# Will this change to a Trainium2 kernel pass its check?

The kernel runs 3 model parts in a row (unet, mamba780, pythia1b) on the 8 cores of one Trainium2 chip. It is written with Tile and Bass and kept as a source tree under src/, which a build step joins into one file. The check builds it, runs it in the instruction-level simulator with the race detector on, and compares the outputs with a reference. The source before the change passes.

## The change

~~~diff
--- a/src/mamba/config.py
+++ b/src/mamba/config.py
@@ -9,7 +9,7 @@
     "mamba780_a_log": (SPEC,),
     "mamba780_skip": (SPEC,),
 }
-GA, GO, TV, TP = 0, 12, 15, 27
+GA, TV, TP, PARAM_ROWS = 0, 12, 24, 32
 ORDER = (2, 0, 1)
 PG, Z, DT, U, WO, END = 34, 40, 46, 52, 58, 59
 
--- a/src/mamba/plan.py
+++ b/src/mamba/plan.py
@@ -20,6 +20,7 @@
     ("sqb", 40960, (128, 10, 384), BF16, M_PRE, M_PRE),
     ("dup", D, (128, 384), BF16, M_PRE, M_PRE),
     ("dg", 0, (128, 20, 128), BF16, M_PRE, M_PROJ),
+    ("gob", 50912, (128, 3), BF16, U_IN, P_AT),
     ("mrows", 50560, (128, 128), BF16, U_IN, M_PRE),
     ("pm", S, (128, 36), F32, M_PRE, P_AT),
     ("rst", S + 160, (128, 3), F32, M_PRE, M_PROJ),
--- a/src/mamba/prenorm.py
+++ b/src/mamba/prenorm.py
@@ -1,6 +1,6 @@
 from src.common import params
 from src.common.kit import ACT, ALU
-from src.mamba.config import EPS, GA, TP, TV
+from src.mamba.config import EPS, GA, PARAM_ROWS, TP, TV
 from src.mamba.weights import PARAM_LOADS
 def setup(kit, n):
     nc, m, s = kit.nc, kit.m, kit.s
@@ -8,7 +8,7 @@
     nc.tensor.wait_ge(s.par[2], 16 * PARAM_LOADS)
     nc.tensor.wait_ge(s.act, n.act)
     nc.tensor.wait_ge(s.dve, n.dve)
-    params.turn(kit, m["mrows"][0:35], kit.psb(7)[:, 0:35]).then_inc(s.pe)
+    params.turn(kit, m["mrows"][0:PARAM_ROWS], kit.psb(7)[:, 0:PARAM_ROWS]).then_inc(s.pe)
     nc.scalar.wait_ge(s.par[2], 16 * PARAM_LOADS)
     nc.scalar.activation(m["aneg"], m["alog"], ACT.Exp).then_inc(s.act)
     for ap, value in ((m["wts"], 1.0), (m["wts"][:, 0:1], 2.0), (m["wts"][0:96, 1:2], 2.0), (m["wts"][0:16, 8:10], 2.0)):
@@ -16,7 +16,7 @@
             v.wait_ge(s.dve, n.dve + 1)
         v.memset(ap, value).then_inc(s.dve)
     v.wait_ge(s.pe, n.pe + 1)
-    v.tensor_copy(m["pm"][:, 0:35], kit.psb(7)[:, 0:35]).then_inc(s.dve)
+    v.tensor_copy(m["pm"][:, 0:PARAM_ROWS], kit.psb(7)[:, 0:PARAM_ROWS]).then_inc(s.dve)
     v.wait_ge(s.act, n.act + 1)
     v.tensor_scalar_mul(m["aneg"], m["aneg"], -1.0).then_inc(s.dve)
     v.wait_ge(s.dve, n.dve + 5)
--- a/src/mamba/ssd.py
+++ b/src/mamba/ssd.py
@@ -2,7 +2,7 @@
 from src.common.arena import F32
 from src.common.kit import ACT, ALU
 from src.mamba import proj
-from src.mamba.config import GO, ORDER
+from src.mamba.config import ORDER
 LANE = {2: 3, 0: 4, 1: 2}
 INSIDE, BEFORE, DECAY, TURNED = (0, 5, 0), (3, None, 3), (None, (1, 2), (1, 2)), (4, 4, 7)
 def wide(col):
@@ -76,12 +76,12 @@
     pe.wait_ge(s.dve, n.dve)
     ps = kit.psb(TURNED[i])
     for k in range(3):
-        mm = pe.transpose(ps[:, 128 * k : 128 * k + 128], m["yb"][:, 128 * k : 128 * k + 128], m["identb"])
+        mm = pe.transpose(ps[:, 128 * k : 128 * k + 128], m["yb"][:, k::3], m["identb"])
     mm.then_inc(s.pe)
     v.wait_ge(s.pe, n.pe + 1)
     for k in range(3):
         part = slice(128 * k, 128 * k + 128)
-        v.tensor_scalar_mul(ys[:, part], ps[:, part], m["pm"][:, GO + k : GO + k + 1]).then_inc(s.dve)
+        v.tensor_scalar_mul(ys[:, part], ps[:, part], m["gob"][:, k : k + 1]).then_inc(s.dve)
     g.wait_ge(s.credit[1], 32)
     g.wait_ge(s.act, n.act + 1)
     g.wait_ge(s.dve, n.dve + 3)
--- a/src/mamba/weights.py
+++ b/src/mamba/weights.py
@@ -1,6 +1,6 @@
 from concourse import bass
 from src.common import stream
-from src.mamba.config import GA, GO, PG, TP, TV
+from src.mamba.config import GA, PG, TP, TV
 def by_tiles(dst, src):
     head = src[0:1280].rearrange("(r x) c -> r x c", x=160)
     yield dst[:, 0:8], head[:, 0:128].rearrange("r x c -> x r c")
@@ -19,23 +19,22 @@
         (m["mu"], u[:, bass.ds(core * 384, 384)]),
     ):
         at = stream.issue(kit, at, by_tiles(dst, src))
-    return stream.issue(kit, at, [(m["mwo"], stream.rows(ins["mamba780_w_o"]))])
-PARAM_LOADS = 6 + 8 + 1 + 3
+    wo = ins["mamba780_w_o"].rearrange("(r p k) c -> p r (k c)", p=128, k=3)
+    return stream.issue(kit, at, [(m["mwo"].rearrange("p (r k) c -> p r (k c)", k=3), wo)])
+PARAM_LOADS = 6 + 2 + 4
 def params(kit):
     nc, m, ins = kit.nc, kit.m, kit.ins
-    core, rows = kit.core["sync"], m["mrows"]
+    core, rows = nc.scalar.partition_id(), m["mrows"]
     g, taps = ins["mamba780_g_a"], ins["mamba780_taps"]
     head = g[0:1280].rearrange("(r x) -> r x", x=160)
-    flat = lambda vec: vec.rearrange("(t k) -> t k", k=128)
     loads = [(rows[GA : GA + 8], head[:, 0:128])]
     loads += [(rows[GA + 8 + a : GA + 9 + a], head[:, 128 + 16 * a : 144 + 16 * a].unsqueeze(0)) for a in range(2)]
     loads += [(rows[GA + 10 : GA + 11], g[1280:1408].unsqueeze(0))]
     loads += [(rows[GA + 11 : GA + 12, 0:96], g[1440:1536].unsqueeze(0)), (rows[GA + 11 : GA + 12, 96:128], g[1408:1440].unsqueeze(0))]
-    loads += [(rows[GO : GO + 3], flat(ins["mamba780_g_o"]))]
-    for j in range(4):
-        loads += [(rows[TV + 3 * j : TV + 3 * j + 3], flat(taps[j, bass.ds(core * 384, 384)]))]
-        loads += [(rows[TP + 2 * j : TP + 2 * j + 2], flat(taps[j, 3072:3328]))]
+    loads += [(rows[TV : TV + 12], taps[:, bass.ds(core * 384, 384)].rearrange("j (t k) -> j t k", k=128))]
+    loads += [(rows[TP : TP + 8], taps[:, 3072:3328].rearrange("j (t k) -> j t k", k=128))]
+    loads += [(m["gob"], ins["mamba780_g_o"].rearrange("(p k) -> p k", k=3))]
     loads += [(m[dst], ins["mamba780_" + n].partition_broadcast(128)) for dst, n in (("dtb", "dt_bias"), ("alog", "a_log"), ("skp", "skip"))]
     for dst, src in loads:
-        nc.sync.dma_start(out=dst, in_=src).then_inc(kit.s.par[2], 16)
+        nc.scalar.dma_start(out=dst, in_=src).then_inc(kit.s.par[2], 16)
 
--- a/src/pythia/attn.py
+++ b/src/pythia/attn.py
@@ -4,17 +4,21 @@
 def project(kit, n, ready):
     nc, m, s = kit.nc, kit.m, kit.s
     v, pe = nc.vector, nc.tensor
-    halves = ((kit.ps[5], 0, 512), (kit.ps[6][:, 0:256], 512, 768))
+    outs = (("pq", kit.ps[5][:, 0:256]), ("pk", kit.ps[5][:, 256:512]), ("pv", kit.ps[6][:, 0:256]))
     for load in range(QKV, QKV + 3):
         pe.wait_ge(s.ring[load % 8], 16 * (load // 8 + 1))
     pe.wait_ge(s.par[4], 16 * PARAM_LOADS)
     for t in range(16):
         pe.wait_ge(s.dve, ready - 15 + t)
         g = slice(32 * (t % 4), 32 * (t % 4) + 32)
-        for ps, a, b in halves:
-            pe.matmul(ps[g], m["hA"][:, t], m["pqkv"][:, t, a:b], start=t < 4, stop=t >= 12 and t % 4 != 0)
-    for ps, a, b in halves:
-        mm = pe.matmul(ps[0:32], m["ones"][0:1, 0:32], m["brow"][:, a:b], start=False, stop=True)
+        for i, (w, ps) in enumerate(outs):
+            if w != "pk":
+                pe.matmul(ps[g], m["hA"][:, t], m[w][:, t], start=t < 4, stop=False, skip_group_check=True)
+            else:
+                pe.matmul(ps[g], m["hA"][:, t], m[w][:, t], start=False, stop=False, skip_group_check=True)
+    for i, (w, ps) in enumerate(outs):
+        row = m["brow"][:, 256 * i : 256 * i + 256]
+        mm = pe.matmul(ps[0:32], m["ones"][0:1, 0:32], row, start=False, stop=True, skip_group_check=True)
     mm.then_inc(s.pe)
     qk = kit.ps[5].rearrange("p (i e) -> p i e", i=2)
     lo, hi = qk[:, :, 0:32], qk[:, :, 32:64]
@@ -52,7 +56,7 @@
     for b in range(24):
         t = FIRST + b
         for e in range(2):
-            pe.matmul(out[:, t : t + 1], m["KT"][:, b, e], m["qT"][:, e, t : t + 1], start=e == 0, stop=e == 1)
+            pe.matmul(out[:, t : t + 1], m["KT"][:, e, 128 * b : 128 * b + 128], m["qT"][:, e, t : t + 1], start=e == 0, stop=e == 1)
     pe.wait_ge(s.dve, dve)
     for e in range(2):
         mm = pe.matmul(kit.ps[6][0:32, 256:257], m["prod"][:, e], m["onesf"][:, 0:1], start=e == 0, stop=e == 1)
--- a/src/pythia/cache.py
+++ b/src/pythia/cache.py
@@ -1,21 +1,21 @@
 from src.pythia.config import K
 def turn(kit, n, groups, banks):
     nc, m, s = kit.nc, kit.m, kit.s
-    flat = m["KT"].rearrange("p b e r -> p (b e r)")
     nc.tensor.wait_ge(s.ring[K % 8], 16 * (K // 8 + 1))
     nc.tensor.wait_ge(s.act, n.act)
     nc.tensor.wait_ge(s.dve, n.dve)
     for i, group in enumerate(groups):
         ps = kit.psb(banks[i % 2])
+        e, j = divmod(8 * group, 24)
         if i >= 2:
             nc.tensor.wait_ge(*((s.dve, n.dve + i // 2) if i % 2 else (s.act, n.act + i // 2)))
         for k in range(8):
-            b, e = divmod(8 * group + k, 2)
-            mm = nc.tensor.transpose(ps[:, 128 * k : 128 * k + 128], m["pK"][:, b, 128 * e : 128 * e + 128], m["identb"])
+            mm = nc.tensor.transpose(ps[:, 128 * k : 128 * k + 128], m["pK"][:, j + k, 128 * e : 128 * e + 128], m["identb"])
         mm.then_inc(s.pe)
         engine = nc.vector if i % 2 else nc.scalar
         engine.wait_ge(s.pe, n.pe + i + 1)
-        out = flat[:, 1024 * group : 1024 * group + 1024]
+        out = m["KT"][:, e].rearrange("q (p j) -> q j p", j=24)[:, j : j + 8]
+        ps = ps.rearrange("q (j p) -> q j p", j=8)
         (nc.vector.tensor_copy(out, ps).then_inc(s.dve) if i % 2 else nc.scalar.copy(out, ps).then_inc(s.act))
     k = len(groups)
     return n._replace(pe=n.pe + k, act=n.act + (k + 1) // 2, dve=n.dve + k // 2)
--- a/src/pythia/ffn.py
+++ b/src/pythia/ffn.py
@@ -23,7 +23,7 @@
     nc.tensor.wait_ge(s.act, act)
     nc.tensor.wait_ge(s.dve, dve)
     for k in range(8):
-        mm = nc.tensor.matmul(ps[:, 32 * k : 32 * k + 32], m["upS"][:, 128 * k : 128 * k + 128], m["sel4b"], start=True, stop=True)
+        mm = nc.tensor.matmul(ps[:, 32 * k : 32 * k + 32], m["upS"][:, k::8], m["sel4b"], start=True, stop=True)
     mm.then_inc(s.pe)
     bias = m["pp"][:, BU : BU + 8].unsqueeze(2).to_broadcast([128, 8, 32])
     nc.vector.wait_ge(s.pe, n.pe + 1)
@@ -58,10 +58,10 @@
         engine = (nc.vector, nc.scalar)[k % 2]
         engine.wait_ge(s.pe, n.pe + 1)
         (nc.scalar.copy(out, kit.ps[bank]).then_inc(s.act) if k % 2 else nc.vector.tensor_copy(out, kit.ps[bank]).then_inc(s.dve))
+    pe.wait_ge(s.act, n.act + 2)
+    pe.wait_ge(s.dve, n.dve + 2)
     for c in range(16):
-        if c % 4 == 0:
-            pe.wait_ge(*((s.act, n.act + c // 8 + 1) if c // 4 % 2 else (s.dve, n.dve + c // 8 + 1)))
-        mm = pe.matmul(kit.ps[4][:, 32 * c : 32 * c + 32], m["dsb"][:, 128 * c : 128 * c + 128], m["sel4b"], start=True, stop=True)
+        mm = pe.matmul(kit.ps[4][:, 32 * c : 32 * c + 32], m["dsb"][:, c::16], m["sel4b"], start=True, stop=True)
     mm.then_inc(s.pe)
     nc.vector.wait_ge(s.pe, n.pe + 2)
     nc.vector.tensor_copy(m["part"], kit.ps[4].rearrange("p (c t) -> p c t", c=16)[:, :, FIRST:]).then_inc(s.dve)
--- a/src/pythia/final.py
+++ b/src/pythia/final.py
@@ -8,8 +8,7 @@
     g.wait_ge(s.dve, n.dve)
     exchange.send(kit, 0, m["GP"], m["part"].rearrange("p c t -> p (c t)"))
     ps = kit.ps[5][:, 0:384].rearrange("p (c t) -> p c t", c=16)
-    for lo, hi in ((0, 12), (12, 16)):
-        pe.matmul(ps[:, lo:hi], m["identb"], m["xs"][:, lo % 12 : lo % 12 + hi - lo, FIRST:], start=lo == 0, stop=False)
+    pe.matmul(ps, m["identb"], m["xs"][:, :, FIRST:], start=True, stop=False)
     pe.wait_ge(s.recv[0], 128)
     for r in range(8):
         mm = pe.matmul(kit.ps[5][:, 0:384], m["identb"], m["GP"][:, r], start=False, stop=r == 7)
@@ -22,8 +21,9 @@
             mm = pe.transpose(kit.psb((6, 0)[half])[0:24, 128 * k : 128 * k + 128], m["fin"][:, 8 * half + k], m["identb"])
         mm.then_inc(s.pe)
     v.wait_ge(s.pe, n.pe + 2)
-    v.tensor_copy(m["orow"][:, 0:1024], kit.psb(6)[0:24]).then_inc(s.dve)
+    dealt = m["orow"].rearrange("q (p t) -> q t p", t=16)
+    v.tensor_copy(dealt[:, 0:8], kit.psb(6)[0:24].rearrange("q (t p) -> q t p", t=8)).then_inc(s.dve)
     nc.scalar.wait_ge(s.pe, n.pe + 3)
-    nc.scalar.copy(m["orow"][:, 1024:2048], kit.psb(0)[0:24]).then_inc(s.act)
+    nc.scalar.copy(dealt[:, 8:16], kit.psb(0)[0:24].rearrange("q (t p) -> q t p", t=8)).then_inc(s.act)
     return n._replace(pe=n.pe + 3, act=n.act + 1, dve=n.dve + 2, sent=n.sent + 16)
 
--- a/src/pythia/norm.py
+++ b/src/pythia/norm.py
@@ -1,30 +1,24 @@
-from src.common import params
 from src.common.kit import ALU
 from src.pythia.config import BA, BD, BM, BO, EPS, GA, GM
 from src.pythia.weights import PARAM_LOADS
 R = slice(96, 128)
-def setup(kit, n, bank):
+def setup(kit, n):
     nc, m, s = kit.nc, kit.m, kit.s
-    nc.tensor.wait_ge(s.par[4], 16 * PARAM_LOADS)
-    nc.tensor.wait_ge(s.dve, n.dve)
-    nc.tensor.wait_ge(s.act, n.act)
-    params.turn(kit, m["prows"][0:104], kit.psb(bank)[:, 0:104]).then_inc(s.pe)
-    nc.vector.wait_ge(s.pe, n.pe + 1)
-    nc.vector.tensor_copy(m["pp"][:, 0:104], kit.psb(bank)[:, 0:104]).then_inc(s.dve)
-    nc.vector.wait_ge(s.dve, n.dve + 1)
+    nc.vector.wait_ge(s.par[4], 16 * PARAM_LOADS)
     nc.vector.tensor_tensor(m["bsum"], m["pp"][:, BO : BO + 16], m["pp"][:, BD : BD + 16], ALU.add).then_inc(s.dve)
-    return n._replace(pe=n.pe + 1, dve=n.dve + 2)
+    return n._replace(dve=n.dve + 1)
 def run(kit, n):
     nc, m, s = kit.nc, kit.m, kit.s
     v, pe = nc.vector, nc.tensor
     x, st = m["Z2"].rearrange("p r c -> p (r c)")[R], m["lst"][R]
     for engine in (v, pe):
         engine.wait_ge(s.recv[5], 64)
-    raw = kit.psb(3)[:, 0:384]
+    raw = kit.psb(3)[:, 0:512]
     pe.wait_ge(s.dve, n.dve)
     pe.wait_ge(s.act, n.act)
-    for t in range(12):
-        mm = pe.transpose(raw[:, 32 * t : 32 * t + 32], x[:, 128 * t : 128 * t + 128], m["identb"][R, R])
+    for t in range(16):
+        pe.transpose(raw[0:96, 32 * t : 32 * t + 32], x[:, t::16], m["identb"][R, R])
+        mm = pe.transpose(raw[96:128, 32 * t : 32 * t + 32], x[:, t:512:16], m["identb"][R, R])
     mm.then_inc(s.pe)
     nc.scalar.wait_ge(s.pe, n.pe + 1)
     nc.scalar.copy(m["xs"], raw.rearrange("p (t k) -> p t k", k=32)).then_inc(s.act)
@@ -49,13 +43,13 @@
     mm.then_inc(s.pe)
     v.wait_ge(s.act, n.act + 1)
     v.wait_ge(s.pe, n.pe + 2)
-    v.tensor_tensor(m["xh"], m["xs"], rows[:, 0:1].to_broadcast([128, 12, 32]), ALU.subtract).then_inc(s.dve)
+    v.tensor_tensor(m["xh"], m["xs"], rows[:, 0:1].to_broadcast([128, 16, 32]), ALU.subtract).then_inc(s.dve)
     v.wait_ge(s.dve, n.dve + 7)
-    v.tensor_tensor(m["xh"], m["xh"], rows[:, 1:2].to_broadcast([128, 12, 32]), ALU.mult).then_inc(s.dve)
+    v.tensor_tensor(m["xh"], m["xh"], rows[:, 1:2].to_broadcast([128, 16, 32]), ALU.mult).then_inc(s.dve)
     v.wait_ge(s.dve, n.dve + 8)
     for name, gain, shift in (("hA", GA, BA), ("hM", GM, BM)):
         for t in range(16):
             g, b = (m["pp"][:, i + t : i + t + 1] for i in (gain, shift))
-            v.tensor_scalar(m[name][:, t], m["xh"][:, t % 12], g, b, ALU.mult, ALU.add).then_inc(s.dve)
+            v.tensor_scalar(m[name][:, t], m["xh"][:, t], g, b, ALU.mult, ALU.add).then_inc(s.dve)
     return n._replace(pe=n.pe + 2, act=n.act + 1, dve=n.dve + 40, pool=n.pool + 1)
 
--- a/src/pythia/plan.py
+++ b/src/pythia/plan.py
@@ -4,20 +4,21 @@
 ROWS = [
     ("pK", 86144, (128, 24, 256), BF16, U_IN, U_O),
     ("pV", 98432, (128, 24, 256), BF16, U_IN, P_AT),
-    ("pqkv", 110720, (128, 16, 768), BF16, U_IN, P_QKV),
+    ("pq", 110720, (128, 16, 256), BF16, U_IN, P_QKV),
+    ("pk", 118912, (128, 16, 256), BF16, U_IN, P_QKV),
+    ("pv", 127104, (128, 16, 256), BF16, U_IN, P_QKV),
     ("pup", 135296, (128, 16, 1024), BF16, U_IN, P_FF),
-    ("KT", 15360, (128, 24, 2, 128), BF16, U_O, P_AT),
+    ("KT", 15360, (128, 2, 3072), BF16, U_O, P_AT),
     ("pwo", 86144, (128, 2, 2048), BF16, M_SSD, P_FF),
     ("pdB", 94336, (128, 1, 2048), BF16, M_SSD, P_FF),
     ("pdA", 51200, (128, 2, 2048), BF16, M_SSD, P_FF),
     ("pdC", 60608, (128, 2, 2048), BF16, M_SSD, P_FF),
     ("pdD", 110720, (128, 3, 2048), BF16, P_AT, P_FF),
-    ("prows", C, (128, 128), BF16, U_IN, P_LN),
     ("brow", C + 256, (1, 768), BF16, U_IN, P_QKV),
     ("cs", C + 1792, (128, 2, 32), BF16, U_IN, P_QKV),
-    ("pp", C + 1920, (128, 112), F32, U_O, P_END),
-    ("xh", 3072, (128, 12, 32), F32, P_LN, P_LN),
-    ("xs", 192704, (128, 12, 32), BF16, P_LN, P_END),
+    ("pp", C + 1920, (128, 104), BF16, U_IN, P_END),
+    ("xh", 3072, (128, 16, 32), F32, P_LN, P_LN),
+    ("xs", 39936, (128, 16, 32), BF16, P_LN, P_END),
     ("hA", 68800, (128, 16, 32), BF16, P_LN, P_QKV),
     ("hM", 69824, (128, 16, 32), BF16, P_LN, P_FF),
     ("lst", 211968, (128, 32), F32, P_LN, P_LN),
@@ -26,10 +27,10 @@
     ("qT", 4608, (128, 2, 32), BF16, P_QKV, P_AT),
     ("s32", 4736, (128, 32), F32, P_QKV, P_AT),
     ("prod", 4864, (128, 2, 32), F32, P_QKV, P_AT),
-    ("qkvT", 39936, (128, 6, 32), F32, P_QKV, P_AT),
-    ("pTb", 40704, (128, 32), BF16, P_AT, P_AT),
-    ("mixT", 40768, (128, 2, 32), BF16, P_AT, P_FF),
-    ("sx", 40896, (32, 8), F32, P_AT, P_AT),
+    ("qkvT", 192704, (128, 6, 32), F32, P_QKV, P_AT),
+    ("pTb", 71392, (128, 32), BF16, P_AT, P_AT),
+    ("mixT", 71456, (128, 2, 32), BF16, P_AT, P_FF),
+    ("sx", 71584, (32, 8), F32, P_AT, P_AT),
     ("sall", 70848, (32, 132), F32, P_AT, P_AT),
     ("pr", 68800, (32, 132), F32, P_AT, P_AT),
     ("upS", T, (128, 1024), BF16, P_QKV, P_FF),
--- a/src/pythia/weights.py
+++ b/src/pythia/weights.py
@@ -1,28 +1,30 @@
-from src.common import params, stream
+from src.common import stream
 from src.pythia.config import PARAMS, QKV
 def cache(kit, name, at):
     src = kit.ins["pythia1b_" + {"pK": "k_past", "pV": "v_past"}[name]]
-    return stream.issue(kit, at, [(kit.m[name], src.rearrange("b one r e -> r (b one) e"))])
+    src = src.rearrange("b one r e -> (b one r) e").rearrange("(p j) e -> p j e", p=128) if name == "pK" else src.rearrange("b one r e -> r (b one) e")
+    return stream.issue(kit, at, [(kit.m[name], src)])
+def dealt(tensor):
+    return tensor.rearrange("(p t) c -> p t c", p=128)
 def first(kit):
     m, ins = kit.m, kit.ins
-    loads = [(m["pqkv"][:, :, 256 * i : 256 * i + 256], stream.rows(ins["pythia1b_w_" + n])) for i, n in enumerate("qkv")]
-    at = stream.issue(kit, QKV, loads)
-    src = stream.rows(ins["pythia1b_w_up"])
+    at = stream.issue(kit, QKV, [(m["p" + n], dealt(ins["pythia1b_w_" + n])) for n in "qkv"])
+    src = dealt(ins["pythia1b_w_up"])
     return stream.issue(kit, at, [(m["pup"][:, 4 * i : 4 * i + 4], src[:, 4 * i : 4 * i + 4]) for i in range(4)])
 def rest(kit, name, at):
     m, ins = kit.m, kit.ins
-    down = stream.rows(ins["pythia1b_w_down"])
+    down = dealt(ins["pythia1b_w_down"])
     src = {"pwo": stream.rows(ins["pythia1b_w_o"]), "pdA": down[:, 0:2], "pdB": down[:, 2:3], "pdC": down[:, 3:5], "pdD": down[:, 5:8]}
     return stream.issue(kit, at, [(m[name], src[name])])
 PARAM_LOADS = len(PARAMS) + 5
 def parameters(kit):
     nc, m, ins = kit.nc, kit.m, kit.ins
-    q, sem, at = nc.sync, kit.s.par[4], 0
+    loads, at = [], 0
     for name, k in PARAMS:
-        params.load_rows(kit, q, sem, m["prows"], at, ins["pythia1b_" + name])
+        loads.append((m["pp"][:, at : at + k], ins["pythia1b_" + name].rearrange("(p t) -> p t", t=k)))
         at += k
-    for i, name in enumerate("qkv"):
-        q.dma_start(out=m["brow"][:, 256 * i : 256 * i + 256], in_=ins["pythia1b_b_" + name].unsqueeze(0)).then_inc(sem, 16)
-    for i, name in enumerate(("cos", "sin")):
-        q.dma_start(out=m["cs"][:, i], in_=ins["pythia1b_" + name].rearrange("a k -> (a k)").partition_broadcast(128)).then_inc(sem, 16)
+    loads += [(m["brow"][:, 256 * i : 256 * i + 256], ins["pythia1b_b_" + n].unsqueeze(0)) for i, n in enumerate("qkv")]
+    loads += [(m["cs"][:, i], ins["pythia1b_" + n].rearrange("a k -> (a k)").partition_broadcast(128)) for i, n in enumerate(("cos", "sin"))]
+    for dst, src in loads:
+        nc.scalar.dma_start(out=dst, in_=src).then_inc(kit.s.par[4], 16)
 
--- a/src/schedule.py
+++ b/src/schedule.py
@@ -16,11 +16,9 @@
     recv = kit.s.recv
     weights.convs(kit)
     weights.projections(kit)
-    mamba_weights.params(kit)
     stream.hold(kit, recv[2], 64)
     pythia_weights.cache(kit, "pK", K)
     pythia_weights.cache(kit, "pV", V)
-    pythia_weights.parameters(kit)
     stream.hold(kit, recv[2], 112)
     mamba_weights.run(kit)
     stream.hold(kit, recv[5], 48)
@@ -28,7 +26,7 @@
 def unet(kit, n):
     n = consts.build(kit, n)
     early_loads(kit)
-    n = intake.run(kit, n)
+    n = intake.run(kit, n, (mamba_weights.params, pythia_weights.parameters))
     n = conv.first(kit, n)
     n = conv.second(kit, n)
     n = attn.run(kit, n)
@@ -49,7 +47,7 @@
     with kit.tc.tile_critical(name="all", done=done):
         n = unet(kit, N())
         turned = n.pe
-        n = norm.setup(kit, n, 4)
+        n = norm.setup(kit, n)
         n = prenorm.setup(kit, n)
         pe.warm(kit, 1, 20)
         n = block.project(kit, n)
--- a/src/unet/intake.py
+++ b/src/unet/intake.py
@@ -54,10 +54,12 @@
     g.tensor_copy(m["po"][:, :, 0:1], mine[:, :, bass.ds(core, 1)]).then_inc(s.pool)
     g.tensor_copy(m["po"][:, :, 1:2], mine[:, :, bass.ds(core // 4 + 8, 1)]).then_inc(s.pool)
     return n._replace(pe=n.pe + 1, dve=n.dve + 1, pool=n.pool + 2)
-def run(kit, n):
+def run(kit, n, loads):
     nc, m, s = kit.nc, kit.m, kit.s
     g = nc.gpsimd
     n = own(kit, n)
+    for load in loads:
+        load(kit)
     n = parameters(kit, n)
     nc.tensor.wait_ge(s.pool, consts.GROUPS)
     n = groupnorm.affine(kit, n, m["pc"][:, G1], m["pc"][:, B1], m["aff"][:, 0], kit.ps[7][:, 256:264], EPS, 1)
~~~

## Review

The change moves tiles xs, qkvT, pTb, mixT and sx, adds gob at 50912, and moves parameter loads to the scalar queue. What are the constants S, C, D and V and the mamba rows?

~~~text
$ cat -n src/mamba/plan.py | sed -n '1,80p'
1	from src.common.arena import BF16, F32, M_OUT, M_PRE, M_PROJ, M_SSD, P_AT, P_END, U_IN, U_O
2	D = 168064
3	S = 5120
4	V = 69824
5	C = 209312
6	ROWS = [
7	    ("mz", 51200, (128, 12, 392), BF16, U_IN, M_PROJ),
8	    ("mu", 60608, (128, 12, 384), BF16, U_IN, M_PROJ),
9	    ("mpg", V, (128, 12, 256), BF16, U_IN, M_PROJ),
10	    ("mwo", 76928, (128, 24, 192), BF16, U_IN, M_OUT),
11	    ("G0", 30720, (128, 10, 512), BF16, U_O, M_SSD),
12	    ("y0n", D, (128, 4, 1536), BF16, M_SSD, P_END),
13	    ("xg", D + 12288, (128, 12, 384), BF16, M_PRE, M_PROJ),
14	    ("up", D + 21504, (128, 5, 388), BF16, M_PROJ, M_PROJ),
15	    ("uS", D + 25408, (128, 5, 384), BF16, M_PROJ, P_AT),
16	    ("sz", D + 29248, (128, 3, 384), BF16, M_PROJ, P_AT),
17	    ("rbc", D + 31552, (128, 384), F32, M_PRE, M_PROJ),
18	    ("t1", D + 33088, (128, 384), F32, M_SSD, P_AT),
19	    ("yb", D + 34624, (128, 384), BF16, M_SSD, P_AT),
20	    ("sqb", 40960, (128, 10, 384), BF16, M_PRE, M_PRE),
21	    ("dup", D, (128, 384), BF16, M_PRE, M_PRE),
22	    ("dg", 0, (128, 20, 128), BF16, M_PRE, M_PROJ),
23	    ("mrows", 50560, (128, 128), BF16, U_IN, M_PRE),
24	    ("pm", S, (128, 36), F32, M_PRE, P_AT),
25	    ("rst", S + 160, (128, 3), F32, M_PRE, M_PROJ),
26	    ("mrs", S + 192, (128, 3, 2), F32, M_OUT, P_AT),
27	    ("dtb", 50816, (128, 6), BF16, U_IN, M_PROJ),
28	    ("alog", 50848, (128, 6), BF16, U_IN, M_PROJ),
29	    ("skp", 50880, (128, 6), BF16, U_IN, P_AT),
30	    ("aneg", S + 320, (128, 6), F32, M_PRE, M_PROJ),
31	    ("wts", S + 352, (128, 10), BF16, M_PRE, M_PRE),
32	    ("dx", S + 384, (128, 3, 6), F32, M_PROJ, M_PROJ),
33	    ("dl", S + 480, (128, 3, 6), F32, M_PROJ, M_PROJ),
34	    ("dt", S + 576, (128, 3, 6), F32, M_PROJ, P_AT),
35	    ("dA", S + 672, (128, 3, 6), F32, M_PROJ, M_SSD),
36	    ("lr", S + 768, (128, 3, 6), F32, M_PROJ, M_SSD),
37	    ("nlr", S + 864, (128, 3, 6), F32, M_PROJ, P_AT),
38	    ("elr", S + 960, (128, 3, 6), F32, M_PROJ, P_AT),
39	    ("dte", S + 1056, (128, 3, 6), F32, M_PROJ, M_SSD),
40	    ("ec", S + 1152, (128, 3, 6), F32, M_PROJ, P_AT),
41	    ("dAb", C, (128, 2, 18), BF16, M_PROJ, P_AT),
42	    ("trib", C + 96, (128, 128), BF16, U_IN, P_AT),
43	    ("vT", S + 1312, (128, 3, 384), BF16, M_PROJ, P_AT),
44	    ("vdt", S + 3616, (128, 3, 384), BF16, M_PROJ, P_AT),
45	    ("vs", S + 5920, (128, 3, 384), BF16, M_PROJ, P_AT),
46	    ("fd", S + 8224, (128, 6, 128), BF16, M_PROJ, P_AT),
47	    ("lk", 47136, (128, 2, 6, 128), BF16, M_PROJ, P_AT),
48	    ("vde", V, (128, 2, 384), BF16, M_SSD, M_SSD),
49	    ("pn", V + 1536, (128, 2, 128), BF16, M_SSD, M_SSD),
50	    ("gT", V + 2048, (128, 3, 128), BF16, M_SSD, P_AT),
51	    ("H", V + 2816, (128, 2, 384), BF16, M_SSD, P_AT),
52	    ("ys", V + 4352, (128, 3, 400), BF16, M_SSD, P_AT),
53	    ("Y2", 40960, (128, 8, 386), BF16, M_PROJ, M_OUT),
54	    ("Y0", D + 12288, (128, 8, 386), BF16, M_SSD, P_AT),
55	    ("Y1", D + 18464, (128, 8, 386), BF16, M_SSD, P_AT),
56	    ("xres", C + 352, (128, 3, 192), BF16, M_SSD, P_AT),
57	    ("yo", C + 1504, (128, 3, 192), BF16, M_SSD, P_AT),
58	    ("Z2", 27648, (128, 8, 192), BF16, M_OUT, P_END),
59	    ("Z0", 30720, (128, 8, 192), BF16, M_OUT, P_END),
60	    ("Z1", 0, (128, 8, 192), BF16, M_OUT, P_END),
61	]
~~~

The lines showed the mamba rows with byte offsets, phase of birth and phase of death; mrows is at 50560 and skp at 50880 with 6 BF16 columns, so the new gob at 50912 follows it. The pythia plan moves xs, qkvT, pTb, mixT and sx. Which tiles does src/pythia/plan.py place, at which offsets and between which phases?

~~~text
$ cat -n src/pythia/plan.py | sed -n '1,80p'
1	from src.common.arena import BF16, F32, M_SSD, P_AT, P_END, P_FF, P_LN, P_QKV, U_IN, U_O
2	C = 206848
3	T = 40960
4	ROWS = [
5	    ("pK", 86144, (128, 24, 256), BF16, U_IN, U_O),
6	    ("pV", 98432, (128, 24, 256), BF16, U_IN, P_AT),
7	    ("pqkv", 110720, (128, 16, 768), BF16, U_IN, P_QKV),
8	    ("pup", 135296, (128, 16, 1024), BF16, U_IN, P_FF),
9	    ("KT", 15360, (128, 24, 2, 128), BF16, U_O, P_AT),
10	    ("pwo", 86144, (128, 2, 2048), BF16, M_SSD, P_FF),
11	    ("pdB", 94336, (128, 1, 2048), BF16, M_SSD, P_FF),
12	    ("pdA", 51200, (128, 2, 2048), BF16, M_SSD, P_FF),
13	    ("pdC", 60608, (128, 2, 2048), BF16, M_SSD, P_FF),
14	    ("pdD", 110720, (128, 3, 2048), BF16, P_AT, P_FF),
15	    ("prows", C, (128, 128), BF16, U_IN, P_LN),
16	    ("brow", C + 256, (1, 768), BF16, U_IN, P_QKV),
17	    ("cs", C + 1792, (128, 2, 32), BF16, U_IN, P_QKV),
18	    ("pp", C + 1920, (128, 112), F32, U_O, P_END),
19	    ("xh", 3072, (128, 12, 32), F32, P_LN, P_LN),
20	    ("xs", 192704, (128, 12, 32), BF16, P_LN, P_END),
21	    ("hA", 68800, (128, 16, 32), BF16, P_LN, P_QKV),
22	    ("hM", 69824, (128, 16, 32), BF16, P_LN, P_FF),
23	    ("lst", 211968, (128, 32), F32, P_LN, P_LN),
24	    ("qkvp", 199616, (128, 3, 256), BF16, P_QKV, P_QKV),
25	    ("rt", 59392, (128, 4, 2, 32), F32, P_QKV, P_QKV),
26	    ("qT", 4608, (128, 2, 32), BF16, P_QKV, P_AT),
27	    ("s32", 4736, (128, 32), F32, P_QKV, P_AT),
28	    ("prod", 4864, (128, 2, 32), F32, P_QKV, P_AT),
29	    ("qkvT", 39936, (128, 6, 32), F32, P_QKV, P_AT),
30	    ("pTb", 40704, (128, 32), BF16, P_AT, P_AT),
31	    ("mixT", 40768, (128, 2, 32), BF16, P_AT, P_FF),
32	    ("sx", 40896, (32, 8), F32, P_AT, P_AT),
33	    ("sall", 70848, (32, 132), F32, P_AT, P_AT),
34	    ("pr", 68800, (32, 132), F32, P_AT, P_AT),
35	    ("upS", T, (128, 1024), BF16, P_QKV, P_FF),
36	    ("dsb", T + 2048, (128, 2048), BF16, P_FF, P_FF),
37	    ("pre", 3072, (128, 8, 32), F32, P_AT, P_FF),
38	    ("hid", 4096, (128, 8, 32), BF16, P_AT, P_FF),
39	    ("part", 59392, (128, 16, 24), BF16, P_END, P_END),
40	    ("fin", 3072, (128, 16, 24), BF16, P_END, P_END),
41	    ("orow", T, (24, 2048), BF16, P_END, P_END),
42	    ("bsum", C + 2368, (128, 16), F32, U_O, P_END),
43	    ("GP", 33792, (128, 8, 384), BF16, P_LN, P_END),
44	]
~~~

Those lines gave offsets and phases. Hazards: xs, qkvT, pTb, mixT, sx or gob sharing bytes; BF16 gob and pp columns as scalar operands; DMA shape of taps; par[2] and par[4] counts; norm.setup without TensorE waits; open accumulation groups in attn.project; interleaved KT writes. In which order does schedule.py run the parts?

~~~text
$ cat -n src/schedule.py | sed -n '1,80p'
1	from src.common import consts, exchange, pe, stream
2	from src.common.kit import N
3	from src.mamba import block, handover, out, prenorm, proj
4	from src.mamba import plan as mamba_plan
5	from src.mamba import weights as mamba_weights
6	from src.pythia import block as pythia_block
7	from src.pythia import cache, norm
8	from src.pythia import plan as pythia_plan
9	from src.pythia import weights as pythia_weights
10	from src.pythia.config import END, K, OUT, V
11	from src.unet import attn, conv, intake, output, weights
12	from src.unet import plan as unet_plan
13	GRANTS = 8
14	ROWS = [*consts.ROWS, *unet_plan.ROWS, *mamba_plan.ROWS, *pythia_plan.ROWS]
15	def early_loads(kit):
16	    recv = kit.s.recv
17	    weights.convs(kit)
18	    weights.projections(kit)
19	    mamba_weights.params(kit)
20	    stream.hold(kit, recv[2], 64)
21	    pythia_weights.cache(kit, "pK", K)
22	    pythia_weights.cache(kit, "pV", V)
23	    pythia_weights.parameters(kit)
24	    stream.hold(kit, recv[2], 112)
25	    mamba_weights.run(kit)
26	    stream.hold(kit, recv[5], 48)
27	    pythia_weights.first(kit)
28	def unet(kit, n):
29	    n = consts.build(kit, n)
30	    early_loads(kit)
31	    n = intake.run(kit, n)
32	    n = conv.first(kit, n)
33	    n = conv.second(kit, n)
34	    n = attn.run(kit, n)
35	    n = cache.turn(kit, n, range(3), (2, 6))
36	    n = output.run(kit, n)
37	    return cache.turn(kit, n, range(3, 6), (2, 6))
38	def settle(kit, n):
39	    g, s = kit.nc.gpsimd, kit.s
40	    for lane, count in ((6, 64), (5, 64), (7, 16), (0, 128)):
41	        g.wait_ge(s.recv[lane], count)
42	    g.wait_ge(s.sent, n.sent)
43	    g.wait_ge(s.gone, 16 * GRANTS)
44	    for i in range(8):
45	        g.wait_ge(s.ring[i], 16 * ((END - 1 - i) // 8 + 1))
46	    g.sem_inc(s.settled, 1)
47	def run(kit):
48	    s, m, done = kit.s, kit.m, {}
49	    with kit.tc.tile_critical(name="all", done=done):
50	        n = unet(kit, N())
51	        turned = n.pe
52	        n = norm.setup(kit, n, 4)
53	        n = prenorm.setup(kit, n)
54	        pe.warm(kit, 1, 20)
55	        n = block.project(kit, n)
56	        stream.hold(kit, s.pe, turned)
57	        at = pythia_weights.rest(kit, "pwo", OUT)
58	        at = pythia_weights.rest(kit, "pdB", at)
59	        for name, group in (("pdA", 8), ("pdC", 17)):
60	            stream.hold(kit, s.pe, n.pe - proj.PE_END + group)
61	            at = pythia_weights.rest(kit, name, at)
62	        n = block.scan(kit, n)
63	        values = n.pool - 4
64	        rows = n
65	        n, qkv = pythia_block.project(kit, n)
66	        stream.hold(kit, s.pe, qkv.pe)
67	        pythia_weights.rest(kit, "pdD", at)
68	        n = pythia_block.attend(kit, n, qkv, values)
69	        settle(kit, n)
70	        done[s.act, rows.act] = [m["y0n"]]
71	        done[s.pool, rows.pool] = [m["y0n"]]
72	        done[s.act, n.act] = done[s.dve, n.dve] = [m["orow"]]
73	        done[s.pool, n.pool] = []
74	        done[s.settled, 1] = [ap for name, ap in m.items() if name not in ("y0n", "orow")] + kit.ps
75	    handover.store(kit)
76	    for b in range(3):
77	        out.store(kit, b)
78	    kit.nc.sync.dma_start(out=kit.outs[2], in_=m["orow"])
~~~

schedule.py runs norm.setup after the second cache.turn, and turned, set at line 51, is the count that the hold at line 56 awaits before the pwo load at line 57. The change does not touch that hold. How does src/common/arena.py check rows for overlap, and which phases are ordered how?

~~~text
$ cat -n src/common/arena.py | sed -n '1,40p'
1	from concourse import mybir
2	F32, BF16 = mybir.dt.float32, mybir.dt.bfloat16
3	BASE, TOTAL = 16512, 212800
4	SIZE = {F32: 4, BF16: 2}
5	(U_IN, U_C1, U_C2, U_QKV, U_AT, U_O, M_PRE, M_PROJ, M_SSD, M_OUT, P_LN, P_QKV, P_AT, P_FF, P_END) = range(15)
6	def nbytes(shape, dtype):
7	    n = SIZE[dtype]
8	    for d in shape[1:]:
9	        n *= d
10	    return -(-n // 32) * 32
11	def check(rows):
12	    for i, (name, off, shape, dtype, first, last) in enumerate(rows):
13	        end = off + nbytes(shape, dtype)
14	        assert off % 32 == 0 and end <= TOTAL, (name, off, end)
15	        for other, o, s, d, f, l in rows[:i]:
16	            apart = o >= end or off >= o + nbytes(s, d) or f > last or first > l
17	            assert apart and other != name, f"{name} meets {other}"
18	def place(nc, rows):
19	    check(rows)
20	    nc.alloc_sbuf_tensor("arena", [128, TOTAL], mybir.dt.uint8)
21	    return {n: nc.alloc_sbuf_tensor_at(n, list(s), d, offset=BASE + o)[:] for n, o, s, d, _, _ in rows}
22	def banks(nc):
23	    return [nc.alloc_psum_tensor(f"bank{i}", [128, 512], F32)[:] for i in range(8)]
~~~

The check asserts on shared bytes within inclusive phase ranges. The larger xh spans 3072 to 5120 and so reaches the bytes of qT 4608, s32 4736 and prod 4864, with different phases. Which engine writes qT, s32 and prod, and after which waits?

~~~text
$ cat -n src/pythia/attn.py | sed -n '1,80p'
1	from src.common.kit import ACT, ALU, AX
2	from src.pythia.config import FIRST, QKV, V
3	from src.pythia.weights import PARAM_LOADS
4	def project(kit, n, ready):
5	    nc, m, s = kit.nc, kit.m, kit.s
6	    v, pe = nc.vector, nc.tensor
7	    halves = ((kit.ps[5], 0, 512), (kit.ps[6][:, 0:256], 512, 768))
8	    for load in range(QKV, QKV + 3):
9	        pe.wait_ge(s.ring[load % 8], 16 * (load // 8 + 1))
10	    pe.wait_ge(s.par[4], 16 * PARAM_LOADS)
11	    for t in range(16):
12	        pe.wait_ge(s.dve, ready - 15 + t)
13	        g = slice(32 * (t % 4), 32 * (t % 4) + 32)
14	        for ps, a, b in halves:
15	            pe.matmul(ps[g], m["hA"][:, t], m["pqkv"][:, t, a:b], start=t < 4, stop=t >= 12 and t % 4 != 0)
16	    for ps, a, b in halves:
17	        mm = pe.matmul(ps[0:32], m["ones"][0:1, 0:32], m["brow"][:, a:b], start=False, stop=True)
18	    mm.then_inc(s.pe)
19	    qk = kit.ps[5].rearrange("p (i e) -> p i e", i=2)
20	    lo, hi = qk[:, :, 0:32], qk[:, :, 32:64]
21	    cos, sin = (m["cs"][:, i : i + 1].to_broadcast([128, 2, 32]) for i in range(2))
22	    v.wait_ge(s.pe, n.pe + 1)
23	    for i, (a, b) in enumerate(((lo, cos), (hi, sin), (hi, cos), (lo, sin))):
24	        v.tensor_tensor(m["rt"][:, i], a, b, ALU.mult).then_inc(s.dve)
25	    v.tensor_copy(m["qkvp"][:, 0:2, 64:256], qk[:, :, 64:256]).then_inc(s.dve)
26	    v.wait_ge(s.dve, n.dve + 4)
27	    v.tensor_tensor(m["qkvp"][:, 0:2, 0:32], m["rt"][:, 0], m["rt"][:, 1], ALU.subtract).then_inc(s.dve)
28	    v.tensor_tensor(m["qkvp"][:, 0:2, 32:64], m["rt"][:, 2], m["rt"][:, 3], ALU.add).then_inc(s.dve)
29	    nc.scalar.wait_ge(s.pe, n.pe + 1)
30	    nc.scalar.copy(m["qkvp"][:, 2], kit.ps[6][:, 0:256]).then_inc(s.act)
31	    return n._replace(pe=n.pe + 1, act=n.act + 1, dve=n.dve + 7)
32	def combine(kit, n, act, dve):
33	    nc, m, s = kit.nc, kit.m, kit.s
34	    v = nc.vector
35	    flat, ps = m["qkvp"].rearrange("p k e -> p (k e)"), kit.ps[4][:, 0:192]
36	    nc.tensor.wait_ge(s.act, act)
37	    nc.tensor.wait_ge(s.dve, dve)
38	    for i in range(6):
39	        mm = nc.tensor.matmul(ps[:, 32 * i : 32 * i + 32], flat[:, 128 * i : 128 * i + 128], m["sel4b"], start=True, stop=True)
40	    mm.then_inc(s.pe)
41	    v.wait_ge(s.pe, n.pe + 1)
42	    v.tensor_copy(m["qT"], ps[:, 0:64].rearrange("p (e t) -> p e t", e=2)).then_inc(s.dve)
43	    v.tensor_copy(m["qkvT"].rearrange("p k t -> p (k t)"), ps).then_inc(s.dve)
44	    v.memset(m["s32"], 0.0).then_inc(s.dve)
45	    v.wait_ge(s.dve, n.dve + 2)
46	    v.tensor_tensor(m["prod"], m["qkvT"][:, 0:2], m["qkvT"][:, 2:4], ALU.mult).then_inc(s.dve)
47	    return n._replace(pe=n.pe + 1, dve=n.dve + 4)
48	def scores(kit, n, dve):
49	    nc, m, s = kit.nc, kit.m, kit.s
50	    pe, out = nc.tensor, kit.ps[5][:, 0:32]
51	    pe.wait_ge(s.dve, dve - 3)
52	    for b in range(24):
53	        t = FIRST + b
54	        for e in range(2):
55	            pe.matmul(out[:, t : t + 1], m["KT"][:, b, e], m["qT"][:, e, t : t + 1], start=e == 0, stop=e == 1)
56	    pe.wait_ge(s.dve, dve)
57	    for e in range(2):
58	        mm = pe.matmul(kit.ps[6][0:32, 256:257], m["prod"][:, e], m["onesf"][:, 0:1], start=e == 0, stop=e == 1)
59	    mm.then_inc(s.pe)
60	    return n._replace(pe=n.pe + 1)
61	def turn(kit, n):
62	    nc, m, s = kit.nc, kit.m, kit.s
63	    v = nc.vector
64	    v.wait_ge(s.pe, n.pe)
65	    v.tensor_copy(m["s32"][:, FIRST:], kit.ps[5][:, FIRST:32]).then_inc(s.dve)
66	    nc.tensor.wait_ge(s.dve, n.dve + 1)
67	    nc.tensor.transpose(kit.ps[6][0:32, 0:128], m["s32"], m["identf"]).then_inc(s.pe)
68	    v.wait_ge(s.pe, n.pe + 1)
69	    v.tensor_copy(m["sall"][:, 0:128], kit.ps[6][0:32, 0:128]).then_inc(s.dve)
70	    v.tensor_copy(m["sall"][:, 128:129], kit.ps[6][0:32, 256:257]).then_inc(s.dve)
71	    return n._replace(pe=n.pe + 1, dve=n.dve + 3)
72	def softmax(kit, n):
73	    nc, m, s = kit.nc, kit.m, kit.s
74	    v, sx, p = nc.vector, m["sx"], m["pr"][:, 0:129]
75	    v.wait_ge(s.dve, n.dve)
76	    v.tensor_reduce(sx[:, 0:1], m["sall"][:, 0:129], AX.X, ALU.max, negate=True).then_inc(s.dve)
77	    v.wait_ge(s.dve, n.dve + 1)
78	    v.tensor_scalar_mul(sx[:, 1:2], sx[:, 0:1], 0.0625).then_inc(s.dve)
79	    nc.scalar.wait_ge(s.dve, n.dve + 2)
80	    nc.scalar.activation(p, m["sall"][:, 0:129], ACT.Exp, bias=sx[:, 1:2], scale=0.0625, accum_out=sx[:, 2:3]).then_inc(s.act)
~~~

VectorE itself writes qT, s32 and prod in combine, after a TensorE wait on the earlier VectorE counts. Which waits and increments does src/pythia/norm.py hold between the lines that the change shows, and how many VectorE increments are counted?

~~~text
$ cat -n src/pythia/norm.py | sed -n '1,65p'
1	from src.common import params
2	from src.common.kit import ALU
3	from src.pythia.config import BA, BD, BM, BO, EPS, GA, GM
4	from src.pythia.weights import PARAM_LOADS
5	R = slice(96, 128)
6	def setup(kit, n, bank):
7	    nc, m, s = kit.nc, kit.m, kit.s
8	    nc.tensor.wait_ge(s.par[4], 16 * PARAM_LOADS)
9	    nc.tensor.wait_ge(s.dve, n.dve)
10	    nc.tensor.wait_ge(s.act, n.act)
11	    params.turn(kit, m["prows"][0:104], kit.psb(bank)[:, 0:104]).then_inc(s.pe)
12	    nc.vector.wait_ge(s.pe, n.pe + 1)
13	    nc.vector.tensor_copy(m["pp"][:, 0:104], kit.psb(bank)[:, 0:104]).then_inc(s.dve)
14	    nc.vector.wait_ge(s.dve, n.dve + 1)
15	    nc.vector.tensor_tensor(m["bsum"], m["pp"][:, BO : BO + 16], m["pp"][:, BD : BD + 16], ALU.add).then_inc(s.dve)
16	    return n._replace(pe=n.pe + 1, dve=n.dve + 2)
17	def run(kit, n):
18	    nc, m, s = kit.nc, kit.m, kit.s
19	    v, pe = nc.vector, nc.tensor
20	    x, st = m["Z2"].rearrange("p r c -> p (r c)")[R], m["lst"][R]
21	    for engine in (v, pe):
22	        engine.wait_ge(s.recv[5], 64)
23	    raw = kit.psb(3)[:, 0:384]
24	    pe.wait_ge(s.dve, n.dve)
25	    pe.wait_ge(s.act, n.act)
26	    for t in range(12):
27	        mm = pe.transpose(raw[:, 32 * t : 32 * t + 32], x[:, 128 * t : 128 * t + 128], m["identb"][R, R])
28	    mm.then_inc(s.pe)
29	    nc.scalar.wait_ge(s.pe, n.pe + 1)
30	    nc.scalar.copy(m["xs"], raw.rearrange("p (t k) -> p t k", k=32)).then_inc(s.act)
31	    for i in range(3):
32	        v.bn_stats(st[:, 6 * i : 6 * i + 6], x[:, 512 * i : 512 * i + 512]).then_inc(s.dve)
33	    v.wait_ge(s.dve, n.dve + 1)
34	    v.tensor_copy(st[:, 18:24], st[:, 0:6]).then_inc(s.dve)
35	    v.wait_ge(s.dve, n.dve + 4)
36	    v.bn_aggr(st[:, 24:26], st[:, 0:24]).then_inc(s.dve)
37	    v.wait_ge(s.dve, n.dve + 5)
38	    v.tensor_scalar_add(st[:, 26:27], st[:, 25:26], EPS).then_inc(s.dve)
39	    nc.gpsimd.wait_ge(s.pool, n.pool)
40	    nc.gpsimd.wait_ge(s.dve, n.dve + 6)
41	    nc.gpsimd.tensor_tensor(st[:, 27:28], st[:, 26:27], m["mhalf"][R], ALU.pow).then_inc(s.pool)
42	    rows = kit.ps[4][:, 0:64].rearrange("p (i k) -> p i k", i=2)
43	    for i, col in enumerate((24, 27)):
44	        if i:
45	            pe.wait_ge(s.pool, n.pool + 1)
46	        else:
47	            pe.wait_ge(s.dve, n.dve + 5)
48	        mm = pe.matmul(rows[:, i], st[:, col : col + 1].to_broadcast([32, 128]), m["identf"][R, R], start=True, stop=True)
49	    mm.then_inc(s.pe)
50	    v.wait_ge(s.act, n.act + 1)
51	    v.wait_ge(s.pe, n.pe + 2)
52	    v.tensor_tensor(m["xh"], m["xs"], rows[:, 0:1].to_broadcast([128, 12, 32]), ALU.subtract).then_inc(s.dve)
53	    v.wait_ge(s.dve, n.dve + 7)
54	    v.tensor_tensor(m["xh"], m["xh"], rows[:, 1:2].to_broadcast([128, 12, 32]), ALU.mult).then_inc(s.dve)
55	    v.wait_ge(s.dve, n.dve + 8)
56	    for name, gain, shift in (("hA", GA, BA), ("hM", GM, BM)):
57	        for t in range(16):
58	            g, b = (m["pp"][:, i + t : i + t + 1] for i in (gain, shift))
59	            v.tensor_scalar(m[name][:, t], m["xh"][:, t % 12], g, b, ALU.mult, ALU.add).then_inc(s.dve)
60	    return n._replace(pe=n.pe + 2, act=n.act + 1, dve=n.dve + 40, pool=n.pool + 1)
~~~

VectorE reads xh in norm.run and writes qT, s32 and prod only after it waits in combine on TensorE, which has waited on the earlier VectorE counts, so the larger xh is read out before they are written. Which lines of src/mamba/ssd.py read pn and vde?

~~~text
$ cat -n src/mamba/ssd.py | sed -n '1,80p'
1	from src.common import exchange
2	from src.common.arena import F32
3	from src.common.kit import ACT, ALU
4	from src.mamba import proj
5	from src.mamba.config import GO, ORDER
6	LANE = {2: 3, 0: 4, 1: 2}
7	INSIDE, BEFORE, DECAY, TURNED = (0, 5, 0), (3, None, 3), (None, (1, 2), (1, 2)), (4, 4, 7)
8	def wide(col):
9	    return col.unsqueeze(2).to_broadcast([128, 6, 64])
10	def heads(ap):
11	    return ap.rearrange("p (h e) -> p h e", h=6)
12	def states(kit, n):
13	    nc, m, s = kit.nc, kit.m, kit.s
14	    v = nc.vector
15	    nc.tensor.wait_ge(s.act, n.act)
16	    nc.tensor.wait_ge(s.dve, n.dve)
17	    for b in range(2):
18	        mm = nc.tensor.matmul(kit.ps[6 + b][:, 0:384], m["pn"][:, b], m["vde"][:, b], start=True, stop=True)
19	    mm.then_inc(s.pe)
20	    v.wait_ge(s.pe, n.pe + 1)
21	    v.tensor_tensor(heads(m["t1"]), heads(kit.ps[6][:, 0:384]), wide(m["ec"][:, 1]), ALU.mult).then_inc(s.dve)
22	    v.wait_ge(s.dve, n.dve + 1)
23	    v.tensor_tensor(m["H"][:, 1], m["t1"], kit.ps[7][:, 0:384], ALU.add).then_inc(s.dve)
24	    nc.scalar.wait_ge(s.dve, n.dve + 1)
25	    nc.scalar.copy(m["H"][:, 0], kit.ps[6][:, 0:384]).then_inc(s.act)
26	    return n._replace(pe=n.pe + 1, act=n.act + 1, dve=n.dve + 2)
27	def values(kit, n, b):
28	    g, m, s = kit.nc.gpsimd, kit.m, kit.s
29	    g.tensor_tensor(heads(m["vdt"][:, b]), heads(m["vT"][:, b]), wide(m["dt"][:, b]), ALU.mult).then_inc(s.pool)
30	    proj.skip(kit, b, slice(0, 384), 0, 6)
31	    return n._replace(pool=n.pool + 2)
32	def quadratic(kit, n, i, values_at, links_at):
33	    nc, m, s = kit.nc, kit.m, kit.s
34	    pe, b = nc.tensor, ORDER[i]
35	    inside = kit.ps[INSIDE[i]][:, 0:384]
36	    pe.wait_ge(s.pool, values_at)
37	    pe.wait_ge(s.dve, links_at)
38	    pe.matmul(inside, m["identb"], m["vs"][:, b], start=True, stop=False)
39	    for h in range(6):
40	        part = slice(64 * h, 64 * h + 64)
41	        mm = pe.matmul(inside[:, part], m["lk"][:, i % 2, h], m["vdt"][:, b, part], start=False, stop=h == 5)
42	    mm.then_inc(s.pe)
43	    if b:
44	        pe.matmul(kit.ps[BEFORE[i]][:, 0:384], m["uS"][:, 4, 128 * b : 128 * b + 128], m["H"][:, b - 1], start=True, stop=True).then_inc(s.pe)
45	def gated(kit, n, i, groups):
46	    v, m, s = kit.nc.vector, kit.m, kit.s
47	    b = ORDER[i]
48	    inside = kit.ps[INSIDE[i]][:, 0:384]
49	    v.wait_ge(s.pe, groups[-1])
50	    if b:
51	        v.tensor_tensor(heads(m["t1"]), heads(kit.ps[BEFORE[i]][:, 0:384]), wide(m["elr"][:, b]), ALU.mult).then_inc(s.dve)
52	        v.wait_ge(s.dve, n.dve + 1)
53	        v.tensor_tensor(m["t1"], m["t1"], inside, ALU.add).then_inc(s.dve)
54	        v.wait_ge(s.dve, n.dve + 2)
55	        v.tensor_tensor(m["yb"], m["t1"], m["sz"][:, b], ALU.mult).then_inc(s.dve)
56	    else:
57	        v.tensor_tensor(m["yb"], inside, m["sz"][:, b], ALU.mult).then_inc(s.dve)
58	    return n._replace(dve=n.dve + (3 if b else 1))
59	def chunk(kit, n, i, values_at):
60	    nc, m, s = kit.nc, kit.m, kit.s
61	    pe, v, g, b = nc.tensor, nc.vector, nc.gpsimd, ORDER[i]
62	    if i:
63	        pe.wait_ge(s.act, n.act)
64	        pe.wait_ge(s.dve, n.dve)
65	        proj.decays(kit, DECAY[i], b)
66	        kit.nc.scalar.wait_ge(s.dve, n.dve)
67	        proj.fades(kit, n, b, (1, 2), DECAY[i])
68	        proj.links(kit, b, i % 2, n.act)
69	        n = n._replace(pe=n.pe + 2, act=n.act + 6, dve=n.dve + 6)
70	    quadratic(kit, n, i, values_at, n.dve)
71	    groups = [n.pe + 1, n.pe + 2] if b else [n.pe + 1]
72	    n = gated(kit, n, i, groups)._replace(pe=groups[-1])
73	    ys = m["ys"][:, i]
74	    nc.scalar.wait_ge(s.dve, n.dve)
75	    nc.scalar.activation(m["t1"], m["yb"], ACT.Square, accum_out=ys[:, 384:386].bitcast(F32)).then_inc(s.act)
76	    pe.wait_ge(s.dve, n.dve)
77	    ps = kit.psb(TURNED[i])
78	    for k in range(3):
79	        mm = pe.transpose(ps[:, 128 * k : 128 * k + 128], m["yb"][:, 128 * k : 128 * k + 128], m["identb"])
80	    mm.then_inc(s.pe)
~~~

The states routine reads pn and vde, at line 18. skp and gob share no bytes. In src/mamba/out.py, which weight index meets which column block of Y, so that the new order of mwo rows and of yb columns can be compared?

~~~text
$ cat -n src/mamba/out.py | sed -n '1,60p'
1	from src.common import exchange
2	from src.common.kit import ALU, AX
3	from src.common.arena import F32
4	from src.mamba.config import COLS, EPS, WO
5	from src.mamba.ssd import LANE
6	GATHERED = {2: 32, 0: 32, 1: 144}
7	ZLANE = {2: 5, 0: 6, 1: 7}
8	def run(kit, n, b, bank):
9	    nc, m, s = kit.nc, kit.m, kit.s
10	    v, pe, g = nc.vector, nc.tensor, nc.gpsimd
11	    Y, r, ps = m[f"Y{b}"], m["mrs"][:, b], kit.ps[bank][:, 0:COLS]
12	    v.wait_ge(s.recv[LANE[b]], GATHERED[b])
13	    sums = Y[:, :, 384:386].bitcast(F32).rearrange("p r one -> p (r one)")
14	    v.tensor_reduce(r[:, 0:1], sums, AX.X, ALU.add).then_inc(s.dve)
15	    v.wait_ge(s.dve, n.dve + 1)
16	    v.tensor_scalar(r[:, 0:1], r[:, 0:1], 1.0 / 3072.0, EPS, ALU.mult, ALU.add).then_inc(s.dve)
17	    g.wait_ge(s.dve, n.dve + 2)
18	    g.tensor_tensor(r[:, 1:2], r[:, 0:1], m["mhalf"], ALU.pow).then_inc(s.pool)
19	    pe.wait_ge(s.recv[LANE[b]], GATHERED[b])
20	    pe.wait_ge(s.ring[WO % 8], 16 * (WO // 8 + 1))
21	    pe.wait_ge(s.dve, n.dve)
22	    pe.wait_ge(s.act, n.act)
23	    for k in range(24):
24	        lhs = Y[:, k // 3, 128 * (k % 3) : 128 * (k % 3) + 128]
25	        mm = pe.matmul(ps, lhs, m["mwo"][:, k], start=k == 0, stop=k == 23)
26	    mm.then_inc(s.pe)
27	    v.wait_ge(s.pool, n.pool + 1)
28	    v.wait_ge(s.pe, n.pe + 1)
29	    v.scalar_tensor_tensor(m["yo"][:, b], ps, r[:, 1:2], m["xres"][:, b], ALU.mult, ALU.add).then_inc(s.dve)
30	    g.wait_ge(*((s.credit[2], 32) if b == 2 else (s.credit[3], 16)))
31	    g.wait_ge(s.dve, n.dve + 3)
32	    exchange.send(kit, ZLANE[b], m[f"Z{b}"], m["yo"][:, b])
33	    return n._replace(pe=n.pe + 1, dve=n.dve + 3, pool=n.pool + 1, sent=n.sent + 16)
34	def store(kit, b):
35	    kit.nc.sync.dma_start(out=kit.outs[1][128 * b : 128 * b + 128], in_=kit.m[f"Z{b}"].rearrange("p r c -> p (r c)"))
~~~

out.py pairs block 3r+k of Y (row r, third k) with mwo[:, 3r+k]; the new order keeps that pairing. The BF16 columns gob and pp now serve as scalar operands of VectorE. What do docs/ say on scalar operand dtypes?

~~~text
$ grep -rnE '(scalar|per-partition).{0,80}(float32|fp32|F32|bf16|BF16|dtype)|(float32|fp32|bf16|dtype).{0,80}(scalar operand|pointer scalar|scalar AP)' docs
(library or docs, not printed)
~~~

docs/trainium-docs/engines/02-vector-engine.md lines 21 to 26 let a one-column operand on VectorE keep its own dtype of 1, 2 or 4 bytes, and ask two such operands of one tensor_scalar to be of equal dtype, as pp gives. In attn.project the change leaves groups on partitions 32 to 128 without stop, with skip_group_check set. docs/trainium-docs/memories/02-psum.md near line 162 treats write flags. Does start=True on pq reach the bytes of pk in the same bank?

~~~text
$ cat -n docs/trainium-docs/memories/02-psum.md | sed -n '120,195p'
(library or docs, not printed)
~~~

02-psum.md lines 126 to 129 and 169 show that start=True on pq clears the bank's flags for each quadrant, that pk then overwrites, and that skipped matmuls open no group. The changed params asks nc.scalar for partition_id. Which lines of src/ set kit.core or use TV, TP, GO or PARAMS?

~~~text
$ grep -rnE 'kit\.core|self\.core|partition_id|\bTV\b|\bTP\b|\bGO\b|PARAMS =|\("(g_a|b_a|g_m|b_m|b_o|b_d|b_up)|handover\.|BU\b.*=|nc\.scalar\.dma_start|issue\(.*scalar' src
src/mamba/handover.py:29:    g.tensor_copy(m["xres"][:, b], m["y0n"][:, b, bass.ds(kit.core["gpsimd"] * COLS, COLS)]).then_inc(s.pool)
src/mamba/config.py:12:GA, GO, TV, TP = 0, 12, 15, 27
src/mamba/block.py:13:    n = handover.block(kit, n, 2, (1, 2))
src/mamba/block.py:18:        n = handover.block(kit, n, b, (1, 2))
src/mamba/weights.py:3:from src.mamba.config import GA, GO, PG, TP, TV
src/mamba/weights.py:13:    m, ins, core = kit.m, kit.ins, kit.core["sync"]
src/mamba/weights.py:26:    core, rows = kit.core["sync"], m["mrows"]
src/mamba/weights.py:34:    loads += [(rows[GO : GO + 3], flat(ins["mamba780_g_o"]))]
src/mamba/weights.py:36:        loads += [(rows[TV + 3 * j : TV + 3 * j + 3], flat(taps[j, bass.ds(core * 384, 384)]))]
src/mamba/weights.py:37:        loads += [(rows[TP + 2 * j : TP + 2 * j + 2], flat(taps[j, 3072:3328]))]
src/mamba/ssd.py:5:from src.mamba.config import GO, ORDER
src/mamba/ssd.py:84:        v.tensor_scalar_mul(ys[:, part], ps[:, part], m["pm"][:, GO + k : GO + k + 1]).then_inc(s.dve)
src/mamba/prenorm.py:3:from src.mamba.config import EPS, GA, TP, TV
src/mamba/prenorm.py:25:            col = TV + 3 * j + k if k < 3 else TP + 2 * j + k - 3
src/pythia/config.py:18:PARAMS = (("g_a", 16), ("b_a", 16), ("g_m", 16), ("b_m", 16), ("b_o", 16), ("b_down", 16), ("b_up", 8))
src/pythia/config.py:19:GA, BA, GM, BM, BO, BD, BU = 0, 16, 32, 48, 64, 80, 96
src/schedule.py:75:    handover.store(kit)
src/common/kit.py:33:        self.core = {}
src/unet/intake.py:46:    g, core, k = nc.gpsimd, kit.core["gpsimd"], 10 * len(HEAD_PARAMS)
src/unet/intake.py:68:    kit.core["gpsimd"] = g.partition_id()
src/unet/config.py:3:PARAMS = ("g_r1", "b_r1", "g_r2", "b_r2", "g_at", "b_at")
src/unet/config.py:5:ROWS = (("b_c1c", "crow1", 0), ("time", "crow1", 1), ("b_c2c", "crow2", 0), ("b_o", "urow_o", 0))
src/unet/config.py:14:HEAD_PARAMS = ("b_q", "b_k", "b_v")
src/unet/attn.py:153:    g, block = nc.gpsimd, kit.core["gpsimd"] % 4
src/unet/weights.py:29:    core, loads = kit.core["sync"], []
src/unet/weights.py:37:    kit.core["sync"] = kit.nc.sync.partition_id()
~~~

prenorm.py line 25 indexes pm by TV + 3j + k, matching the row order. Whether a 12-row destination is allowed against a source of shape j, t, k stays open. Also open is whether the detector compares exact SBUF bytes for the interleaved KT and orow writes. The layouts, counts and waits that were read agree. What does the check report on the changed kernel?

## Verdict

1. The change deals channels as 16p+t (8p+k, 3p+k), loads pp and gob directly, moves parameter loads to ScalarE and moves small tiles.
2. Bytes: xs 39936+1024 ends at 40960, after GP (33792+6144=39936); G0 dies at M_SSD. qkvT 192704+768=193472, where uS starts; Y1 ends at 192704. sall ends at 71392 with rounding; sx ends at 71616, before gT at 71872. pn's read, ssd.py line 18, precedes them. xh ends at 5120, where pm starts; VectorE reads xh before it writes qT, s32 and prod.
3. Counts: 6+2+4=12 mamba loads; pythia keeps len(PARAMS)+5. VectorE now waits on par[4] itself. prenorm.setup keeps TensorE's par[2], act and dve waits.
4. PSUM: pq start=True clears the bank flags per quadrant, pk then overwrites; skip_group_check opens no group (02-psum.md lines 126-129, 169).
5. Values: norm partitions 96-127 take x[0:512], the old wrap; out.py line 25 keeps 3r+k; PARAMS total 6*16+8=104. BF16 scalars are allowed (02-vector-engine.md lines 21-26).
6. ffn waits for both act+2 and dve+2 before strided dsb reads.
7. Open: DMA of (12,128) from (4,3,128), and SBUF granularity for interleaved KT and orow writers. The DMA shape weighs most; it is likely accepted, and exact byte comparison is likely.

Forecast: passes.

## The check

~~~text
tile_stack_unet_mamba780_pythia1b.py: 36 modules, 1821 lines
Relative error of output 0 in the simulator: 3.719e-03
Relative error of output 1 in the simulator: 5.310e-03
Relative error of output 2 in the simulator: 6.105e-03
1 passed
~~~

## What the pass rests on

The check passed, with relative errors of 3.719e-03, 5.310e-03 and 6.105e-03, so the DMA shape and the interleaved KT and orow writes did not fail. pp is now filled by DMA from the ScalarE queue, and norm.setup reads it on VectorE. Does the kernel fail once VectorE loses its wait on par[4]?

In norm.setup of src/pythia/norm.py VectorE waits for par[4] at 16 * PARAM_LOADS before it adds two blocks of 16 bias columns of pp into bsum. The DMA loads on the ScalarE queue now write pp directly, where TensorE formerly waited and VectorE copied pp itself. The TensorE wait on par[4] in attn.project comes after these readings. Without the VectorE wait, nothing that was read orders the loads before the addition, so the race detector likely reports a data race on pp.

~~~diff
--- a/src/pythia/norm.py
+++ b/src/pythia/norm.py
@@ -4,7 +4,6 @@
 R = slice(96, 128)
 def setup(kit, n):
     nc, m, s = kit.nc, kit.m, kit.s
-    nc.vector.wait_ge(s.par[4], 16 * PARAM_LOADS)
     nc.vector.tensor_tensor(m["bsum"], m["pp"][:, BO : BO + 16], m["pp"][:, BD : BD + 16], ALU.add).then_inc(s.dve)
     return n._replace(dve=n.dve + 1)
 def run(kit, n):
~~~

The build should succeed, and the simulator should stop with a RaceCondition: the VectorE addition into bsum in norm.setup reads pp without order after the DMA writes issued on the ScalarE queue.

~~~text
tile_stack_unet_mamba780_pythia1b.py: 36 modules, 1820 lines
E   concourse.bass_interp.WorkerRaceCondition: Worker process crashed during simulation: 1 (exit code 1), 2 (exit code 1), 3 (exit code 1), 4 (exit code 1), 5 (exit code 1), 7 (exit code 1), 8 (exit code 1)
E   Worker 1 raised bass_rust.RaceCondition: Single-core race (core 0)
E   READ(timed_kernel/pp_211) without proper synchronization with prior op WRITE(timed_kernel/pp_211) that updates par4 to 80, but this READ only waited on par4 >= 0. The prior op is SDMA packets on HWDGE queue of Activation (qActDynamicHW) engines 0,1,2,3,4,5,6,7,8,9,10,11,12,13,14,15 (#29 on engine 0).
E   Prior Instruction I-468 : ACT DMACopy out=[dt.bfloat16@timed_kernel/pp_211_set+64:[[104, 128], [1, 16]]] in=[dt.bfloat16@pythia1b_b_o_set:[[16, 128], [1, 16]]] queue=qActDynamicHW mode=Copy oob_is_err=True cce_op=AluOpType.bypass single_packet=False ant_dge_precooked=True  update:S[par4]+=16 layer=timed_kernel
E   Current Instruction I-1540 : DVE TensorTensor out=[dt.float32@timed_kernel/bsum_235_set:[[16, 128], [1, 16]]] in=[dt.bfloat16@timed_kernel/pp_211_set+64:[[104, 128], [1, 16]], dt.bfloat16@timed_kernel/pp_211_set+80:[[104, 128], [1, 16]]] op=AluOpType.add  update:S[dve_at]++1 layer=timed_kernel
E   Prior WRITE AP: PhysicalAccessPattern(ap=[[104, 128], [1, 16]], offset=64, dtype=dt.bfloat16, dynamic_ap_info=None, memref='timed_kernel/pp_211', memsetref='timed_kernel/pp_211_set', shape_register=None, bass_ap=None)
E   Current READ AP: PhysicalAccessPattern(ap=[[104, 128], [1, 16]], offset=64, dtype=dt.bfloat16, dynamic_ap_info=None, memref='timed_kernel/pp_211', memsetref='timed_kernel/pp_211_set', shape_register=None, bass_ap=None)
E   Shadow view of prior WRITE:143
E   Shadow view of current READ:143
E   Prior Instruction Traceback:
E     File "test_sim_stack_unet_mamba780_pythia1b.py", line 1161, in test_tile_stack_unet_mamba780_pythia1b
E       _rtest()
E     File "test_sim_stack_unet_mamba780_pythia1b.py", line 867, in test_tile_stack_unet_mamba780_pythia1b
E       _ret = tile_stack_unet_mamba780_pythia1b_kernel(tc, ins, outs)
E     File "src/main.py:10, in tile_stack_unet_mamba780_pythia1b_kernel
E       schedule__run(kit)
E     File "src/schedule.py:48, in schedule__run
E       n = schedule__unet(kit, common_kit__N())
E     File "src/schedule.py:29, in schedule__unet
E       n = unet_intake__run(kit, n, (mamba_weights__params, pythia_weights__parameters))
E     File "src/unet/intake.py:62, in unet_intake__run
E       load(kit)
E     File "src/pythia/weights.py:29, in pythia_weights__parameters
E       nc.scalar.dma_start(out=dst, in_=src).then_inc(kit.s.par[4], 16)
E   Current Instruction Traceback:
E     File "test_sim_stack_unet_mamba780_pythia1b.py", line 1161, in test_tile_stack_unet_mamba780_pythia1b
E       _rtest()
E     File "test_sim_stack_unet_mamba780_pythia1b.py", line 867, in test_tile_stack_unet_mamba780_pythia1b
E       _ret = tile_stack_unet_mamba780_pythia1b_kernel(tc, ins, outs)
E     File "src/main.py:10, in tile_stack_unet_mamba780_pythia1b_kernel
E       schedule__run(kit)
E     File "src/schedule.py:50, in schedule__run
E       n = pythia_norm__setup(kit, n)
E     File "src/pythia/norm.py:7, in pythia_norm__setup
E       nc.vector.tensor_tensor(m["bsum"], m["pp"][:, pythia_config__BO : pythia_config__BO + 16], m["pp"][:, pythia_config__BD : pythia_config__BD + 16], common_kit__ALU.add).then_inc(s.dve)
E   caused by RuntimeError: in instruction I-1540: OpDebugInfo(OpDebugInfoData { op_name: None, tensorizer_id: None, filename: Some("tile_stack_unet_mamba780_pythia1b.py"), lineno: Some(1003), bass_funcname: Some("pythia_norm__setup"), kernel_name: Some("test_tile_stack_unet_mamba780_pythia1b:timed_kernel"), 
E   (The other workers' errors are in this exception's `raised`, and on stderr.)
1 failed
~~~

## Why

In the changed kernel, parameters in src/pythia/weights.py fills pp by DMA from the ScalarE queue, each load adding 16 to par[4]. In norm.setup of src/pythia/norm.py, VectorE waits for par[4] to reach 16 * PARAM_LOADS before it adds two 16-column blocks of pp into bsum. With that wait alone removed, worker 1 raised a RaceCondition: the addition's read of pp had waited only on par4 >= 0, while the b_o load, which writes one of the two blocks, updates par4 to 80. The runs do not isolate the new tile offsets, the dealt layouts or the pq, pk and pv accumulation.

In both passing versions bsum came behind a par[4] wait, TensorE's before the turn of prows in the old source and VectorE's own in the changed one; without the latter the changed kernel failed.

Read before the verdict: src/mamba/plan.py:1-80, src/pythia/plan.py:1-80, src/schedule.py:1-80, src/common/arena.py:1-40, src/pythia/attn.py:1-80, src/pythia/norm.py:1-65, src/mamba/ssd.py:1-80, src/mamba/out.py:1-60, docs/trainium-docs/memories/02-psum.md:120-195.
